# Will this change to a Trainium2 kernel pass its check?

The kernel runs 4 model parts in a row (lintf, samvit, mingru, tinystar) on the 8 cores of one Trainium2 chip. It is written with Tile and Bass and kept as a source tree under src/, which a build step joins into one file. The check builds it, runs it in the instruction-level simulator with the race detector on, and compares the outputs with a reference. The source before the change passes.

## The change

~~~diff
--- a/src/common/consts.py
+++ b/src/common/consts.py
@@ -5,7 +5,7 @@
 PLAN = pack("const", 0, (FIRST, LAST), [
     ("ident", (128, 128), BF16),
     ("flip", (128, 224), BF16),
-    ("eps", (128, 2), F32),
+    ("eps", (128, 3), F32),
     ("ones", (128, 1), BF16),
     ("stat", (128, 2, 6), F32),
     ("mean", (128, 2), F32),
@@ -15,7 +15,7 @@
     pool, ident, flip = p.pool, p.t("ident"), p.t("flip")
     a = pool.memset(ident, 0.0)
     p.ident_ready = pool.after(a).affine_select(ident, ident, [[-1, 128]], ALU.not_equal, 1.0, base=0, channel_multiplier=1)
-    for i, value in enumerate(EPS):
+    for i, value in enumerate((*EPS, 0.5)):
         p.eps_ready = pool.memset(p.t("eps")[:, i : i + 1], value)
     pool.memset(p.t("ones"), 1.0)
     a = pool.memset(flip, 0.0)
--- a/src/mingru/mlp.py
+++ b/src/mingru/mlp.py
@@ -47,7 +47,7 @@
     bank.free = parts[1]
     return parts[0]
 def output(p):
-    t, bank = p.t, p.bank[6]
+    t, bank = p.t, p.bank[1]
     m = rows_again(p, bank, t("m.yT"), p.bank[RESIDUAL].free)
     bank.free = p.act.after(m).copy(t("m.y2"), bf16(bank, C.ROWS)[:, 0:512])
     return bank.free
--- a/src/mingru/scan.py
+++ b/src/mingru/scan.py
@@ -9,8 +9,8 @@
     mf, mu, my = chain(p, f, over(t("m.wf")), [pieces.there, p.stream.mark("m.wf", "m.wu", "m.wy"), [p.bank[b].free for b in (4, 5, 6)]]), chain(p, u, over(t("m.wu"))), chain(p, y, over(t("m.wy")))
     th, keep, feed, trail, side = (t("m." + n) for n in ("th", "keep", "feed", "trail", "side"))
     a = p.act.after(mf, columns_ready).activation(th, f, FN.Tanh, bias=cols[:, C.SHIFTED : C.SHIFTED + 1], scale=0.5)
-    k = p.dve.after(a).tensor_scalar(keep, th, 0.5, 0.5, ALU.mult, ALU.add)
-    b = p.pool.after(a).tensor_scalar(feed, th, -0.5, 0.5, ALU.mult, ALU.add)
+    k = p.act.after(a).activation(keep, th, FN.Identity, bias=p.t("eps")[:, 2:3], scale=0.5)
+    b = p.dve.after(a).tensor_scalar(feed, th, -0.5, 0.5, ALU.mult, ALU.add)
     d = p.dve.after(mu, b).scalar_tensor_tensor(feed, u, cols[:, C.BIAS_U : C.BIAS_U + 1], feed, ALU.add, ALU.mult)
     s = p.act.after(my).activation(side, y, FN.Silu)
     p.bank[4].free, p.bank[5].free, p.bank[6].free = a, d, s
--- a/src/schedule.py
+++ b/src/schedule.py
@@ -88,11 +88,9 @@
             warm.spin(p, 1, 1)
             y2 = m_mlp.stage(p, trail)
             t_query.prepare(p, pieces.here)
-            q, k, v = t_query.stage(p, y2)
-            y2 = m_mlp.output(p)
+            q, k, hT = t_query.stage(p, y2)
             outs = [(slots.by_fours(p.gathered[name]), lambda rank, name=name: t("m." + name)) for name in ("y1", "y2")]
-            exchange.to_first(p, "y1y2", outs, [y1, y2])
-            mT = t_attend.stage(p, q, k, v)
+            mT = t_attend.stage(p, q, k, hT, lambda: exchange.to_first(p, "y1y2", outs, [y1, m_mlp.output(p)]))
             h2 = t_mlp.project(p, mT)
             h2s = exchange.gather(p, "h2s", t("t.h2s"), t("t.h2T").rearrange("p k r -> p (k r)"), h2)
             for name in p.gathered:
--- a/src/tinystar/attend.py
+++ b/src/tinystar/attend.py
@@ -1,8 +1,7 @@
 from src.common.isa import ALU, FN, XY
 from src.common.turn import bf16
 from src.tinystar import config as C
-from src.tinystar.query import keep_values, new_values
-from src.tinystar.residual import early
+from src.tinystar.query import keep_values, new_rows, new_values
 ODD = 321
 MIX = 3
 def scores(p, g, q, k):
@@ -55,9 +54,11 @@
         d = p.dve.after(k).tensor_copy(t("t.mT")[64 * par : 64 * par + 64, :, :], by_seq[:, :, 6 * par : 6 * par + 6].rearrange("p b j -> p j b"))
     bank.free = d
     return d
-def stage(p, q, k, v):
+def stage(p, q, k, hT, gap):
     groups = range(C.GROUPS)
     raw = [scores(p, g, q, k) for g in groups]
+    v = new_rows(p, hT)
+    gap()
     new = new_values(p, v)
     tops = [highest(p, g, raw[g]) for g in groups]
     marks = [raised(p, g, tops[g]) for g in groups]
@@ -69,6 +70,5 @@
         values(p, g, by_keys[g], None, range(5))
     for g in groups:
         m = values(p, g, None, kept, (5,))
-    early(p)
     return collected(p, m, p.dve.after(marks[-1]).reciprocal(p.t("t.inv"), p.t("t.tot")))
 
--- a/src/tinystar/config.py
+++ b/src/tinystar/config.py
@@ -4,9 +4,9 @@
 TOTAL = 96
 VOID = -32768.0
 GROUPS, PER_GROUP, PAD = 3, 4, 32
-GAIN_A, BIAS_A, GAIN_M, BIAS_M, BIAS_Q, BIAS_UP = range(0, 36, 6)
+GAIN_A, BIAS_A, GAIN_M, BIAS_M, BIAS_Q, BIAS_O, BIAS_UP = range(0, 42, 6)
 ORDER = (0, 1, 2, 3, 0, 1)
 ROW_O, ROW_DOWN, ROW_K, ROW_V = range(4)
-TALL = ("g_a", "b_a", "g_m", "b_m", "b_q", "b_up")
+TALL = ("g_a", "b_a", "g_m", "b_m", "b_q", "b_o", "b_up")
 COLS = (slice(0, 512), slice(512, 768))
 
--- a/src/tinystar/mlp.py
+++ b/src/tinystar/mlp.py
@@ -1,5 +1,5 @@
 from src.common.gelu import up_gelu
-from src.common.isa import FN
+from src.common.isa import ALU, FN
 from src.common.mm import bias_row, chain
 from src.common.thin import rows_again, turned_product, view
 from src.common.turn import bf16
@@ -9,10 +9,10 @@
 from src.tinystar.residual import B, TURNED, banks
 def project(p, mT):
     t, bank = p.t, p.bank[TURNED]
-    x1 = view(bank, 6, B)
-    m = turned_product(p, bank, t("t.wo"), [(k, t("t.mT")[:, k, :]) for k in range(6)], B, 6, [mT, p.stream.mark("t.wo")], onto=True)
-    xb = p.dve.after(m).tensor_copy(t("t.xb"), x1)
-    bank.free = p.dve.tensor_copy(t("t.cg"), x1)
+    product = view(bank, 6, B)
+    m = turned_product(p, bank, t("t.wo"), [(k, t("t.mT")[:, k, :]) for k in range(6)], B, 6, [mT, p.stream.mark("t.wo")])
+    xb = p.dve.after(m, p.res).tensor_tensor(t("t.xb"), product, t("t.res"), ALU.add)
+    bank.free = p.dve.tensor_tensor(t("t.cg"), product, t("t.res"), ALU.add)
     h2 = norm(p, t("t.h2T"), t("t.cg"), t("t.xb"), range(6), C.GAIN_M, C.BIAS_M, xb, bank.free)
     p.act.engine.preload_act_table(FN.Gelu_apprx_tanh)
     return h2
--- a/src/tinystar/plan.py
+++ b/src/tinystar/plan.py
@@ -3,8 +3,8 @@
 FIRST, A, M, S = "l_attend", "t_attend", "t_mlp", "t_sum"
 PLAN = [
     *pack("const", 4608, ("s_attend", S), [
-        ("t.cols", (128, 34), F32),
-        ("t.tall", (33, 128), BF16),
+        ("t.cols", (128, 40), F32),
+        ("t.tall", (39, 128), BF16),
         ("t.sel", (12, 96), BF16),
         ("t.swap", (128, 128), BF16),
     ]),
@@ -49,6 +49,7 @@
         ("t.mix", (128, 3, 64), BF16),
         ("t.x1", (12, 768), BF16),
         ("t.hid", (128, 3, 96), BF16),
+        ("t.res", (128, 6, 12), F32),
     ]),
     *pack("w2", 0, (A, S), [
         ("t.pr", (128, 3, 2, 384), BF16),
--- a/src/tinystar/query.py
+++ b/src/tinystar/query.py
@@ -4,6 +4,7 @@
 from src.common.thin import layer_norm, over_rows, tile, view
 from src.common.vectors import columns
 from src.tinystar import config as C
+from src.tinystar.residual import early
 B = C.SEQS
 def ahead(p):
     t, pool = p.t, p.pool
@@ -13,7 +14,7 @@
     pool.tensor_copy(t("t.swap")[:, 0:64], t("ident")[:, 64:128])
     pool.tensor_copy(t("t.swap")[:, 64:128], t("ident")[:, 0:64])
     p.voids = pool.memset(t("t.void"), C.VOID)
-    pool.after(p.stream.mark("t.pick")).tensor_copy(t("t.sel"), t("t.pick"))
+    p.prepared = pool.after(p.stream.mark("t.pick")).tensor_copy(t("t.sel"), t("t.pick"))
 def prepare(p, free):
     pool, t = p.pool.after(free), p.t
     roots(p)
@@ -26,13 +27,14 @@
     t, cols = p.t, p.t("t.cols")
     x = t("m.yT")[:, :, 0:B]
     hT = norm(p, t("t.hT"), x, x, C.ORDER, C.GAIN_A, C.BIAS_A, y2)
+    p.res = early(p, y2)
     p.doubled = p.dve.after(p.stream.mark("t.wk")).tensor_copy(t("t.wk")[:, :, 1, :], t("t.wk")[:, :, 0, :])
     q, qb = None, p.bank[1]
     for j in range(6):
         q = chain(p, qb.ap[:, j * B : j * B + B], cols_by(t("t.hT"), t("t.wq"), tile(j)), [hT, p.stream.mark("t.wq0", "t.wq1"), qb.free])
     q = p.dve.after(q, p.bias_q).scalar_tensor_tensor(t("t.qT"), view(qb, 6, B), C.SCALE, over_rows(cols[:, C.BIAS_Q : C.BIAS_Q + 6], B), ALU.mult, ALU.add)
     qb.free = q
-    s = chain(p, p.bank[0].ap[:, 0 : 6 * B], [(t("t.swap"), t("t.qT").rearrange("p k r -> p (k r)"))], [q, p.bank[0].free])
+    s = chain(p, p.bank[0].ap[:, 0 : 6 * B], [(t("t.swap"), t("t.qT").rearrange("p k r -> p (k r)"))], [q, p.prepared, p.bank[0].free])
     swapped = view(p.bank[0], 6, B)
     marks = []
     for lo, even, odd in ((0, t("t.qT"), swapped), (64, swapped, t("t.qT"))):
@@ -40,7 +42,7 @@
             dst, part = t("t.qq")[lo : lo + 64, :, first : first + 6], src[lo : lo + 64, :, :].rearrange("p k r -> p r k")
             marks.append(p.act.after(s, p.zeros).copy(dst, part) if src is swapped else p.dve.after(s, p.zeros).tensor_copy(dst, part))
     p.bank[0].free = marks
-    return marks, new_key(p, hT), new_rows(p, hT)
+    return marks, new_key(p, hT), hT
 def new_key(p, hT):
     t, kb = p.t, p.bank[2]
     wk = t("t.wk").rearrange("p k a e -> p k (a e)")
@@ -48,7 +50,7 @@
     kb.free = p.act.after(k).copy(t("t.kT")[64:128, :, 2, 64], kb.ap[64:128, 0:B])
     return kb.free
 def new_rows(p, hT):
-    t, vb = p.t, p.bank[3]
+    t, vb = p.t, p.bank[0]
     steps = rows_by(t("t.hT"), t("t.wv"), slice(0, 64)) + [bias_row(p, t("t.rows"), C.ROW_V, slice(0, 64), B)]
     v = chain(p, vb.ap[:B, 0:64], steps, [hT, vb.free, p.stream.mark("t.wv")])
     vb.free = p.act.after(v).copy(t("t.vnew"), vb.ap[:B, 0:64])
--- a/src/tinystar/residual.py
+++ b/src/tinystar/residual.py
@@ -1,14 +1,14 @@
-from src.common.mm import bias_col
-from src.common.thin import onto_tiles, tile, view
+from src.common.isa import ALU
+from src.common.thin import over_rows
 from src.tinystar import config as C
 B = C.SEQS
 TURNED = 1
 PAIR = 2
 def banks(p, rows):
     return [p.pairs[PAIR][:rows, 0, :], p.pairs[PAIR][:rows, 1, 0:256]]
-def early(p):
-    t, bank = p.t, p.bank[TURNED]
-    x = lambda k: (t("ident"), t("m.yT")[:, C.ORDER[k], 0:B])
-    steps = [(k, *step) for k in range(6) for step in (x(k), bias_col(p, t("t.rows"), C.ROW_O, tile(k), B))]
-    return onto_tiles(p, view(bank, 6, B), steps, bank.free)
+def early(p, y2):
+    t = p.t
+    bias = t("t.cols")[:, C.BIAS_O : C.BIAS_O + 6]
+    p.pool.after(y2).tensor_tensor(t("t.res")[:, 0:4, :], t("m.yT")[:, :, 0:B], over_rows(bias[:, 0:4], B), ALU.add)
+    return p.pool.tensor_tensor(t("t.res")[:, 4:6, :], t("m.yT")[:, 0:2, 0:B], over_rows(bias[:, 4:6], B), ALU.add)
 
~~~

## Review

The change moves output() to bank 1, new_rows to bank 0, adds t.res in pack and a third eps column. What order do the stages have in src/schedule.py, and what surrounds the moved exchange?

~~~text
$ cat -n src/schedule.py | sed -n '32,111p'
32	    t_small, keys, values, t_first, t_late = t_loads.batches(p, core)
33	    for small in (s_small, m_small, t_small):
34	        p.stream.park(small)
35	    for batches in (s_weights, gates, keys, m_wo, m_mlp_weights, t_first, values, t_late):
36	        p.stream.add(batches)
37	def run(tc, ins, outs):
38	    with ExitStack() as stack, tc.manual_schedule():
39	        p = Program(tc, ins, outs, PLAN, stack)
40	        t, nc = p.t, p.nc
41	        p.stream.add(l_loads.batches(p))
42	        side = nc.vector.snap(nc.vector.partition_id() // 4)
43	        p.gathered = slots.gathered(p)
44	        with p.section("stack"):
45	            p.stream.through("l.rows2")
46	            core = nc.sync.partition_id()
47	            fill(p, core)
48	            norm.roots(p)
49	            consts.make(p)
50	            nc.gpsimd.remote_dma_hostgen_rebase()
51	            k, mine = l_attend.stage(p)
52	            states = exchange.gather(p, "states", t("l.states"), t("l.mine").rearrange("p j f -> p (j f)"), mine)
53	            s_attend.empty(p)
54	            p.stream.unpark("s.vec", "s.rows")
55	            p.stream.through("l.down1", after=states.here)
56	            parts = l_mlp.stage(p, l_mix.stage(p, k, states), lambda: s_attend.ahead(p), lambda: s_attend.prepare(p))
57	            norm.roots(p)
58	            rows, ready = l_mlp.send(p, 0, side, parts[0])
59	            p.stream.through("s.up2", after=rows.here)
60	            late = lambda: rest.append(l_mlp.send(p, 1, side, parts[1])[1])
61	            rest = []
62	            qk, v = s_attend.stage(p, l_mlp.output(p, 0, ready), late)
63	            folds = m_windows.prepare(p)
64	            mT = s_scores.stage(p, qk, v)
65	            (heads,) = exchange.swap(p, ("heads", t("s.other"), t("s.mT").rearrange("p j r -> p (j r)"), mT))
66	            p.stream.through("t.kn1", after=heads.here)
67	            s_mlp.early(p, mT)
68	            own = lambda rank: t("l.y")[:, 1 - rank // 4, :]
69	            other_work = lambda: exchange.to_first(p, "y0", [(slots.by_rank(p.gathered["y0"]), own)], l_mlp.output(p, 1, rest))
70	            halves, tails = s_mlp.stage(p, heads, other_work)
71	            p.stream.through("m.wo", after=halves.here)
72	            ready = m_windows.ahead(p)
73	            piece = m_windows.stage(p, folds, ready, halves.there)
74	            p.act.engine.preload_act_table(FN.Silu)
75	            pieces = exchange.gather(p, "pieces", t("m.pieces"), t("m.piece").rearrange("p k r -> p (k r)"), piece)
76	            p.stream.through("m.up", after=pieces.here)
77	            y1 = m_windows.rows(p, tails.there)
78	            t_query.ahead(p)
79	            p.dve.after(p.stream.mark("t.vec")).tensor_scalar(t("t.eighth"), t("t.rows")[0:2, :], 0.125, None, ALU.mult)
80	            t_keys.turn(p, range(0, 5), (4, 5, 6, 7))
81	            warm.spin(p, 1, 2)
82	            g = m_scan.stage(p, pieces, ready)
83	            norm.roots(p)
84	            trail = exchange.scatter(p, "trail", t("m.gT"), t("m.g"), g)
85	            p.stream.through("m.down", after=trail.here)
86	            m_mlp.early(p, y1)
87	            t_keys.turn(p, range(5, 12), (3, 4, 5, 6))
88	            warm.spin(p, 1, 1)
89	            y2 = m_mlp.stage(p, trail)
90	            t_query.prepare(p, pieces.here)
91	            q, k, v = t_query.stage(p, y2)
92	            y2 = m_mlp.output(p)
93	            outs = [(slots.by_fours(p.gathered[name]), lambda rank, name=name: t("m." + name)) for name in ("y1", "y2")]
94	            exchange.to_first(p, "y1y2", outs, [y1, y2])
95	            mT = t_attend.stage(p, q, k, v)
96	            h2 = t_mlp.project(p, mT)
97	            h2s = exchange.gather(p, "h2s", t("t.h2s"), t("t.h2T").rearrange("p k r -> p (k r)"), h2)
98	            for name in p.gathered:
99	                p.foreign.append((h2s.here.sem, h2s.here.count, p.gathered[name]))
100	            t_mlp.rows(p)
101	            warm.spin(p, 6, 2)
102	            part = t_mlp.stage(p, h2s)
103	            shares = exchange.scatter(p, "shares", t("t.shares"), t("t.part"), part, "R p (S c) -> S p R c")
104	            exchange.gather(p, "all", t("t.all"), t("t.y"), t_total.stage(p, shares))
105	        with tc.If(core == 0):
106	            outputs.copy(p, p.outs[0], p.gathered["y0"], 8)
107	            outputs.copy(p, p.outs[1], p.gathered["y1"], 4)
108	            n = 8 * m_config.CRIT
109	            outputs.copy(p, p.outs[2][m_config.LENGTH - n :, :], p.gathered["y2"][:n, :], 3)
110	            outputs.copy(p, p.outs[2][: m_config.LENGTH - n, :], p.gathered["y2"][n:, :], 7)
111	        nc.scalar.dma_start(out=p.outs[3], in_=t("t.all").rearrange("p s c -> p (s c)"))
~~~

How is t.res packed and what else lies in the same space of src/tinystar/plan.py?

~~~text
$ cat -n src/tinystar/plan.py | sed -n '1,61p'
1	from src.common.arena import pack
2	from src.common.isa import BF16, F32
3	FIRST, A, M, S = "l_attend", "t_attend", "t_mlp", "t_sum"
4	PLAN = [
5	    *pack("const", 4608, ("s_attend", S), [
6	        ("t.cols", (128, 34), F32),
7	        ("t.tall", (33, 128), BF16),
8	        ("t.sel", (12, 96), BF16),
9	        ("t.swap", (128, 128), BF16),
10	    ]),
11	    *pack("const", 15616, (FIRST, S), [
12	        ("t.rows", (4, 768), BF16),
13	        ("t.eighth", (2, 768), BF16),
14	        ("t.pick", (12, 96), F32),
15	        ("t.void", (1, 63), BF16),
16	    ]),
17	    *pack("w4", 0, (FIRST, A), [
18	        ("t.kn", (128, 12, 6, 64), BF16),
19	        ("t.vn", (128, 12, 6, 64), BF16),
20	    ]),
21	    *pack("w4", 18432, ("s_mlp", A), [("t.kT", (128, 12, 3, 128), BF16)]),
22	    *pack("w1", 36864, ("m_scan", A), [
23	        ("t.wq", (128, 6, 768), BF16),
24	        ("t.wk", (128, 6, 2, 64), BF16),
25	        ("t.wv", (128, 6, 64), BF16),
26	    ]),
27	    *pack("w2", 20480, ("m_scan", S), [
28	        ("t.wo", (128, 6, 768), BF16),
29	        ("t.up", (128, 6, 384), BF16),
30	        ("t.down", (128, 3, 768), BF16),
31	    ]),
32	    *pack("act", 2048, (A, S), [
33	        ("t.c", (128, 6, 12), F32),
34	        ("t.sq", (128, 6, 12), BF16),
35	        ("t.cg", (128, 6, 12), F32),
36	        ("t.root", (128, 12), F32),
37	        ("t.hT", (128, 6, 12), BF16),
38	        ("t.xb", (128, 6, 12), BF16),
39	        ("t.qT", (128, 6, 12), BF16),
40	        ("t.vnew", (12, 64), BF16),
41	        ("t.top", (128, 3), F32),
42	        ("t.tot", (128, 3), F32),
43	        ("t.inv", (128, 3), F32),
44	        ("t.mT", (128, 6, 12), BF16),
45	        ("t.h2T", (128, 6, 12), BF16),
46	    ]),
47	    *pack("act", 4096, (A, S), [
48	        ("t.qq", (128, 12, 32), BF16),
49	        ("t.mix", (128, 3, 64), BF16),
50	        ("t.x1", (12, 768), BF16),
51	        ("t.hid", (128, 3, 96), BF16),
52	    ]),
53	    *pack("w2", 0, (A, S), [
54	        ("t.pr", (128, 3, 2, 384), BF16),
55	        ("t.prT", (128, 3, 6, 128), BF16),
56	    ]),
57	    *pack("w2", 9216, (M, S), [
58	        ("t.part", (96, 768), BF16),
59	        ("t.y", (96, 96), BF16),
60	    ]),
61	]
~~~

src/schedule.py lines 51 to 104 give the order; src/tinystar/plan.py line 47 packs t.res last in act from 4096, and line 5 packs t.cols in const from 4608. How does pack round offsets and check lives?

~~~text
$ cat -n src/common/arena.py | sed -n '1,51p'
1	from concourse import mybir
2	from src.common.isa import BF16, F32
3	STAGES = ("l_attend", "l_mlp", "s_attend", "s_mlp", "m_scan", "m_gates", "m_mlp", "t_attend", "t_mlp", "t_sum")
4	SIZES = {
5	    "const": 19968,
6	    "w1": 49152,
7	    "w2": 61440,
8	    "w3": 11264,
9	    "w4": 27648,
10	    "recv": 17664,
11	    "act": 22528,
12	}
13	START = {}
14	for _name, _size in SIZES.items():
15	    START[_name] = sum(SIZES[k] for k in START)
16	TOTAL = sum(SIZES.values())
17	WIDTH = {BF16: 2, F32: 4}
18	def pack(region, start, span, items):
19	    out, at = [], start
20	    for name, shape, dtype in items:
21	        free = WIDTH[dtype]
22	        for n in shape[1:]:
23	            free *= n
24	        out.append((name, START[region] + at, free, shape, dtype, (STAGES.index(span[0]), STAGES.index(span[1]))))
25	        at += (free + 31) // 32 * 32
26	    assert at <= SIZES[region], f"{region}: {at} bytes packed, {SIZES[region]} in the region"
27	    return out
28	def check(plan):
29	    assert len({p[0] for p in plan}) == len(plan), "two tensors of one name"
30	    for i, (a, at, n, _, _, span) in enumerate(plan):
31	        for b, bt, m, _, _, other in plan[:i]:
32	            if at < bt + m and bt < at + n and span[0] <= other[1] and other[0] <= span[1]:
33	                raise AssertionError(f"{a} and {b} share bytes in one stage")
34	class Arena:
35	    def __init__(self, tc, plan, stack):
36	        check(plan)
37	        nc = self.nc = tc.nc
38	        base = (nc.sbuf_base + 63) // 64 * 64
39	        pad = base - nc.sbuf_base
40	        stack.enter_context(nc.sbuf_tensor("arena", [128, TOTAL + pad], mybir.dt.uint8))
41	        self.plan = {p[0]: p for p in plan}
42	        self.base, self.placed = base, {}
43	        self.pairs = [stack.enter_context(nc.psum_tensor(f"pair{i}", [128, 2, 512], F32)) for i in range(4)]
44	    def ap(self, name):
45	        if name not in self.placed:
46	            _, at, _, shape, dtype, _ = self.plan[name]
47	            self.placed[name] = self.nc.alloc_sbuf_tensor_at(name, list(shape), dtype, offset=self.base + at)
48	        t = self.placed[name]
49	        return t[tuple(slice(None) for _ in shape_of(t))]
50	def shape_of(t):
51	    return t.shape
~~~

Which tensors does src/mingru/plan.py keep alive into the TinyStar stages, in act and const?

~~~text
$ cat -n src/mingru/plan.py | sed -n '1,47p'
1	from src.common.arena import pack
2	from src.common.isa import BF16, F32
3	FIRST, A, G, M, T = "l_attend", "m_scan", "m_gates", "m_mlp", "t_attend"
4	PLAN = [
5	    *pack("const", 1024, ("s_attend", M), [
6	        ("m.tall", (6, 128), BF16),
7	        ("m.wide", (1, 512), BF16),
8	        ("m.rows", (1, 512), BF16),
9	        ("m.cols", (128, 15), F32),
10	        ("m.fold", (128, 64), BF16),
11	        ("m.order", (64, 40), BF16),
12	    ]),
13	    *pack("w3", 0, (FIRST, M), [
14	        ("m.wy", (128, 4, 128), BF16),
15	        ("m.wu", (128, 4, 128), BF16),
16	        ("m.wf", (128, 4, 128), BF16),
17	        ("m.wo", (128, 8, 512), BF16),
18	    ]),
19	    *pack("w1", 0, ("m_scan", M), [
20	        ("m.gate", (128, 4, 768), BF16),
21	        ("m.up", (128, 4, 768), BF16),
22	        ("m.down", (128, 6, 512), BF16),
23	    ]),
24	    *pack("act", 0, (A, T), [("m.y1", (64, 768), BF16)]),
25	    *pack("act", 2048, (A, M), [
26	        ("m.xq", (128, 4, 40), BF16),
27	        ("m.sq", (128, 4, 40), BF16),
28	        ("m.xg", (128, 4, 40), F32),
29	        ("m.root", (128, 40), F32),
30	        ("m.piece", (128, 4, 40), BF16),
31	    ]),
32	    *pack("act", 5120, (A, M), [
33	        ("m.th", (128, 320), F32),
34	        ("m.keep", (128, 320), F32),
35	        ("m.feed", (128, 320), F32),
36	        ("m.trail", (128, 320), F32),
37	        ("m.side", (128, 320), F32),
38	        ("m.g", (128, 8, 40), BF16),
39	    ]),
40	    *pack("act", 12288, (A, T), [
41	        ("m.sg", (128, 6, 80), F32),
42	        ("m.hid", (128, 6, 80), BF16),
43	        ("m.pT", (128, 4, 40), BF16),
44	        ("m.yT", (128, 4, 40), BF16),
45	        ("m.y2", (40, 512), BF16),
46	    ]),
47	]
~~~

How do the stages of src/mingru/mlp.py use banks, m.yT and rows_again?

~~~text
$ cat -n src/mingru/mlp.py | sed -n '1,53p'
1	from src.common import exchange
2	from src.common.isa import ALU, FN
3	from src.common.mm import bias_col, chain
4	from src.common.thin import onto_tiles, rms_norm, rows_again, tile, turned_product, view
5	from src.common.turn import bf16
6	from src.common.warm import spin
7	from src.mingru import config as C
8	RESIDUAL = 7
9	RING = ((1, 2), (3, 4))
10	HALF = 3
11	def rows_of(p, who):
12	    return view(p.bank[RESIDUAL], 4, C.BOTH)[:, :, who * C.ROWS : (who + 1) * C.ROWS]
13	def early(p, y1):
14	    t, bank = p.t, p.bank[RESIDUAL]
15	    steps = [(k, *step) for k in range(4) for step in ((t("m.y1")[:, tile(k)], t("m.order")), bias_col(p, t("m.rows"), 0, tile(k), C.ROWS))]
16	    return onto_tiles(p, rows_of(p, 0), steps, [y1, bank.free])
17	def stage(p, trail):
18	    t, rows, bank = p.t, C.ROWS, p.bank[RESIDUAL]
19	    x1, h2T = rows_of(p, 0), t("m.h2")[:, 0, :]
20	    steps = [(r, t("m.gT")[:, r, :]) for r in range(8)]
21	    m = turned_product(p, bank, t("m.wo"), steps, rows, 4, [trail.there, p.stream.mark("m.wo")], onto=True, pitch=C.BOTH)
22	    sq = p.act.after(m).activation(t("m.sq"), x1, FN.Square)
23	    spin(p, 1, 2)
24	    gain = t("m.cols")[:, C.GAIN_M : C.GAIN_M + 4]
25	    h2 = rms_norm(p, h2T.rearrange("p (k r) -> p k r", k=4), x1, t("m.sq"), gain, (t("m.xg"), t("m.root")), C.EPS, p.bank[0], sq)
26	    p.act.engine.preload_act_table(FN.Silu)
27	    (far,) = exchange.swap(p, ("m_h2", t("m.h2")[:, 1, :], h2T, h2))
28	    p.stream.through("t.wq1", after=far.here)
29	    spin(p, 1, 3)
30	    hid, both = [], t("m.h2").rearrange("p s (k r) -> p s k r", k=4)
31	    for c, (gb, ub) in enumerate(RING):
32	        for b, w in ((gb, t("m.gate")), (ub, t("m.up"))):
33	            for n in range(HALF):
34	                cols = slice(n * C.BOTH, (n + 1) * C.BOTH)
35	                m = chain(p, p.bank[b].ap[:, cols], [(w[:, k, tile(HALF * c + n)], both[:, :, k, :]) for k in range(4)], [h2, far.there, p.stream.mark("m.gate", "m.up"), p.bank[b].free])
36	            if b == gb:
37	                g = p.act.after(m).activation(t("m.sg")[:, HALF * c : HALF * c + HALF, :], view(p.bank[gb], HALF, C.BOTH), FN.Silu)
38	        hid.append(p.dve.after(m, g).tensor_tensor(t("m.hid")[:, HALF * c : HALF * c + HALF, :], view(p.bank[ub], HALF, C.BOTH), t("m.sg")[:, HALF * c : HALF * c + HALF, :], ALU.mult))
39	        p.bank[gb].free, p.bank[ub].free = g, hid[-1]
40	    steps = [(j, t("m.hid")[:, j, :], hid[j // HALF], p.stream.mark("m.down")) for j in range(2 * HALF)]
41	    m = turned_product(p, bank, t("m.down"), steps, C.BOTH, 4, onto=True)
42	    share = p.dve.after(m).tensor_copy(t("m.pT"), rows_of(p, 1))
43	    (swapped,) = exchange.swap(p, ("m_p", t("m.far"), t("m.pT").rearrange("p k r -> p (k r)"), share))
44	    p.stream.through("t.down", after=swapped.here)
45	    other = t("m.far").rearrange("p (k r) -> p k r", k=4)
46	    parts = [p.dve.after(swapped.there, share).tensor_tensor(t("m.yT")[:, :, s], x1[:, :, s], other[:, :, s], ALU.add) for s in (slice(0, C.CRIT), slice(C.CRIT, rows))]
47	    bank.free = parts[1]
48	    return parts[0]
49	def output(p):
50	    t, bank = p.t, p.bank[6]
51	    m = rows_again(p, bank, t("m.yT"), p.bank[RESIDUAL].free)
52	    bank.free = p.act.after(m).copy(t("m.y2"), bf16(bank, C.ROWS)[:, 0:512])
53	    return bank.free
~~~

What waits and bank uses stand in src/tinystar/query.py?

~~~text
$ cat -n src/tinystar/query.py | sed -n '1,70p'
1	from src.common.isa import ALU
2	from src.common.mm import bias_col, bias_row, chain, cols_by, rows_by
3	from src.common.norm import roots
4	from src.common.thin import layer_norm, over_rows, tile, view
5	from src.common.vectors import columns
6	from src.tinystar import config as C
7	B = C.SEQS
8	def ahead(p):
9	    t, pool = p.t, p.pool
10	    m = columns(p, t("t.cols"), [(t("t.tall"), [tile(0)])], 3, p.stream.mark("t.vec"), p.act)
11	    bias = t("t.cols")[:, C.BIAS_Q : C.BIAS_Q + 6]
12	    p.bias_q = pool.after(m).tensor_scalar(bias, bias, C.SCALE, None, ALU.mult)
13	    pool.tensor_copy(t("t.swap")[:, 0:64], t("ident")[:, 64:128])
14	    pool.tensor_copy(t("t.swap")[:, 64:128], t("ident")[:, 0:64])
15	    p.voids = pool.memset(t("t.void"), C.VOID)
16	    pool.after(p.stream.mark("t.pick")).tensor_copy(t("t.sel"), t("t.pick"))
17	def prepare(p, free):
18	    pool, t = p.pool.after(free), p.t
19	    roots(p)
20	    p.zeros = pool.memset(t("t.qq"), 0.0)
21	def norm(p, out, x, xb, order, gain, bias, ready, x_ready=None):
22	    t, cols = p.t, p.t("t.cols")
23	    room = [t("t.c")[:, 0 : x.shape[1], :], t("t.sq")[:, 0 : x.shape[1], :], t("t.cg"), t("t.root")]
24	    return layer_norm(p, out, x, xb, order, cols[:, gain : gain + 6], cols[:, bias : bias + 6], room, C.EPS, p.bank[0], ready, x_ready)
25	def stage(p, y2):
26	    t, cols = p.t, p.t("t.cols")
27	    x = t("m.yT")[:, :, 0:B]
28	    hT = norm(p, t("t.hT"), x, x, C.ORDER, C.GAIN_A, C.BIAS_A, y2)
29	    p.doubled = p.dve.after(p.stream.mark("t.wk")).tensor_copy(t("t.wk")[:, :, 1, :], t("t.wk")[:, :, 0, :])
30	    q, qb = None, p.bank[1]
31	    for j in range(6):
32	        q = chain(p, qb.ap[:, j * B : j * B + B], cols_by(t("t.hT"), t("t.wq"), tile(j)), [hT, p.stream.mark("t.wq0", "t.wq1"), qb.free])
33	    q = p.dve.after(q, p.bias_q).scalar_tensor_tensor(t("t.qT"), view(qb, 6, B), C.SCALE, over_rows(cols[:, C.BIAS_Q : C.BIAS_Q + 6], B), ALU.mult, ALU.add)
34	    qb.free = q
35	    s = chain(p, p.bank[0].ap[:, 0 : 6 * B], [(t("t.swap"), t("t.qT").rearrange("p k r -> p (k r)"))], [q, p.bank[0].free])
36	    swapped = view(p.bank[0], 6, B)
37	    marks = []
38	    for lo, even, odd in ((0, t("t.qT"), swapped), (64, swapped, t("t.qT"))):
39	        for first, src in ((0, even), (6, odd)):
40	            dst, part = t("t.qq")[lo : lo + 64, :, first : first + 6], src[lo : lo + 64, :, :].rearrange("p k r -> p r k")
41	            marks.append(p.act.after(s, p.zeros).copy(dst, part) if src is swapped else p.dve.after(s, p.zeros).tensor_copy(dst, part))
42	    p.bank[0].free = marks
43	    return marks, new_key(p, hT), new_rows(p, hT)
44	def new_key(p, hT):
45	    t, kb = p.t, p.bank[2]
46	    wk = t("t.wk").rearrange("p k a e -> p k (a e)")
47	    k = chain(p, kb.ap[:, 0:B], cols_by(t("t.hT"), wk, tile(0)) + [bias_col(p, t("t.rows"), C.ROW_K, tile(0), B)], [hT, p.doubled, kb.free])
48	    kb.free = p.act.after(k).copy(t("t.kT")[64:128, :, 2, 64], kb.ap[64:128, 0:B])
49	    return kb.free
50	def new_rows(p, hT):
51	    t, vb = p.t, p.bank[3]
52	    steps = rows_by(t("t.hT"), t("t.wv"), slice(0, 64)) + [bias_row(p, t("t.rows"), C.ROW_V, slice(0, 64), B)]
53	    v = chain(p, vb.ap[:B, 0:64], steps, [hT, vb.free, p.stream.mark("t.wv")])
54	    vb.free = p.act.after(v).copy(t("t.vnew"), vb.ap[:B, 0:64])
55	    return vb.free
56	def new_values(p, v):
57	    t, marks = p.t, []
58	    for bank, seqs in ((0, range(0, 8)), (1, range(8, B))):
59	        for b in seqs:
60	            lane = p.pe.after(v, p.bank[bank].free)
61	            out = p.bank[bank].ap[64:65, (b % 8) * 64 : (b % 8) * 64 + 64]
62	            m = (lane if b == seqs[-1] else lane.quiet).matmul(out, t("ident")[:B, b : b + 1], t("t.vnew"), start=True, stop=True)
63	        marks.append((bank, seqs, m))
64	    return marks
65	def keep_values(p, part):
66	    bank, seqs, m = part
67	    src = p.bank[bank].ap[64:65, 0 : 64 * len(seqs)].rearrange("p (b e) -> p b e", e=64)
68	    dst = p.t("t.vn")[64:65, seqs[0] : seqs[-1] + 1, 5, :]
69	    p.bank[bank].free = p.act.after(m, p.stream.mark("t.vn0", "t.vn1", "t.vn2")).copy(dst, src)
70	    return p.bank[bank].free
~~~

Which banks do scores, values and collected use in src/tinystar/attend.py, and with which waits?

~~~text
$ cat -n src/tinystar/attend.py | sed -n '1,73p'
1	from src.common.isa import ALU, FN, XY
2	from src.common.turn import bf16
3	from src.tinystar import config as C
4	from src.tinystar.query import keep_values, new_values
5	from src.tinystar.residual import early
6	ODD = 321
7	MIX = 3
8	def scores(p, g, q, k):
9	    t, pair = p.t, p.pairs[1 + g]
10	    for s in range(C.PER_GROUP):
11	        b, out = C.PER_GROUP * g + s, slice(C.PAD * s, C.PAD * s + C.PAD)
12	        for half in range(2):
13	            lo = 64 * half
14	            lane = p.pe.after(q, k, p.bank[2 + 2 * g].free, p.bank[3 + 2 * g].free)
15	            lane.quiet.matmul(pair[out, half, 0:384], t("t.qq")[lo : lo + 64, b, :], t("t.kT")[lo : lo + 64, b, :, :].rearrange("p i n -> p (i n)"), start=True, stop=True)
16	    ones = t("ident")[0:1, 0:1].to_broadcast([1, 128])
17	    return p.pe.after(p.voids).matmul(pair[:, 1, ODD:384], ones, t("t.void"), start=False, stop=True, skip_group_check=True)
18	def highest(p, g, m):
19	    return p.dve.after(m).tensor_reduce(p.t("t.top")[:, g : g + 1], p.pairs[1 + g][:, :, 0:384], XY, ALU.max, negate=True)
20	def raised(p, g, top):
21	    t, pair = p.t, p.pairs[1 + g]
22	    m = p.act.after(top).activation(t("t.pr")[:, g, :, :], pair[:, :, 0:384], FN.Exp, bias=t("t.top")[:, g : g + 1], accum_out=t("t.tot")[:, g : g + 1])
23	    p.bank[2 + 2 * g].free = p.bank[3 + 2 * g].free = m
24	    return m
25	def weights(p, g, m):
26	    t, bank = p.t, p.bank[2 + 2 * g]
27	    dst = bf16(bank)[:, 0:768].rearrange("p (j r) -> p j r", j=6)
28	    for j in range(6):
29	        lane = p.pe.after(m, bank.free)
30	        a = (j // 2) * 128
31	        k = (lane if j == 5 else lane.quiet).transpose(dst[:, j, :], t("t.pr")[:, g, j % 2, a : a + 128], t("ident"))
32	    bank.free = p.dve.after(k).tensor_copy(t("t.prT")[:, g, :, :], dst)
33	    return bank.free
34	def values(p, g, m, v, blocks):
35	    t, out = p.t, p.bank[MIX].ap[:, 64 * g : 64 * g + 64]
36	    for j in blocks:
37	        n = 128 if j < 5 else 65
38	        for s in range(C.PER_GROUP):
39	            b, rows = C.PER_GROUP * g + s, slice(C.PAD * s, C.PAD * s + C.PAD)
40	            lane = p.pe.after(m, p.stream.mark("t.vn0", "t.vn1", "t.vn2"), v if j == 5 else None, p.bank[MIX].free)
41	            last = j == 5 and s == 3 and g == C.GROUPS - 1
42	            r = (lane if last else lane.quiet).matmul(out[rows, :], t("t.prT")[:n, g, j, rows], t("t.vn")[:n, b, j, :], start=g == 0 and j == 0, stop=j == 5, skip_group_check=True)
43	    return r
44	def collected(p, m, inv):
45	    t, bank = p.t, p.bank[6]
46	    src = p.bank[MIX].ap[:, 0:192].rearrange("p (g e) -> p g e", g=3)
47	    d = p.dve.after(m, inv).tensor_tensor(t("t.mix"), src, t("t.inv").rearrange("p (g a) -> p g a", a=1).to_broadcast([128, 3, 64]), ALU.mult)
48	    p.bank[MIX].free = d
49	    dst = bf16(bank)[0:64, 0:384]
50	    for g in range(C.GROUPS):
51	        lane = p.pe.after(d, bank.free)
52	        k = (lane if g == 2 else lane.quiet).transpose(dst[:, 128 * g : 128 * g + 128], t("t.mix")[:, g, :], t("ident"))
53	    by_seq = dst.rearrange("p (b r) -> p b r", r=C.PAD)
54	    for par in range(2):
55	        d = p.dve.after(k).tensor_copy(t("t.mT")[64 * par : 64 * par + 64, :, :], by_seq[:, :, 6 * par : 6 * par + 6].rearrange("p b j -> p j b"))
56	    bank.free = d
57	    return d
58	def stage(p, q, k, v):
59	    groups = range(C.GROUPS)
60	    raw = [scores(p, g, q, k) for g in groups]
61	    new = new_values(p, v)
62	    tops = [highest(p, g, raw[g]) for g in groups]
63	    marks = [raised(p, g, tops[g]) for g in groups]
64	    kept = [keep_values(p, part) for part in new]
65	    by_keys = [weights(p, 0, marks[0])]
66	    for g in groups:
67	        if g < 2:
68	            by_keys.append(weights(p, g + 1, marks[g + 1]))
69	        values(p, g, by_keys[g], None, range(5))
70	    for g in groups:
71	        m = values(p, g, None, kept, (5,))
72	    early(p)
73	    return collected(p, m, p.dve.after(marks[-1]).reciprocal(p.t("t.inv"), p.t("t.tot")))
~~~

How do rows_again, turned_product, onto_tiles and over_rows work in src/common/thin.py?

~~~text
$ cat -n src/common/thin.py | sed -n '1,60p'
1	from src.common.isa import ALU
2	from src.common.mm import chain
3	from src.common.norm import root_of
4	from src.common.turn import bf16
5	def tile(k):
6	    return slice(128 * k, 128 * k + 128)
7	def view(bank, tiles, rows):
8	    return bank.ap[:, 0 : tiles * rows].rearrange("p (k r) -> p k r", k=tiles)
9	def turned_product(p, bank, w, steps, rows, tiles, ready=None, onto=False, pitch=None):
10	    pitch = pitch or rows
11	    for i, (k, x, *marks) in enumerate(steps):
12	        for j in range(tiles):
13	            last = i == len(steps) - 1 and j == tiles - 1
14	            lane = p.pe.after(ready, marks, None if onto else bank.free)
15	            m = (lane if last else lane.quiet).matmul(
16	                bank.ap[:, j * pitch : j * pitch + rows], w[:, k, tile(j)], x,
17	                start=i == 0 and j == 0 and not onto, stop=last, skip_group_check=True)
18	    return m
19	def onto_tiles(p, out, steps, ready):
20	    for i, (k, a, b) in enumerate(steps):
21	        lane = p.pe.after(ready)
22	        m = (lane if i == len(steps) - 1 else lane.quiet).matmul(out[:, k, :], a, b, start=i == 0, stop=True, skip_group_check=True)
23	    return m
24	def sums(p, bank, parts, ready):
25	    ones = p.t("ones").to_broadcast([128, 128])
26	    return chain(p, bank.ap[:, 0 : parts[0].shape[-1]], [(ones, x) for x in parts], [ready, bank.free])
27	def over_tiles(x, tiles):
28	    rows = x.shape[-1]
29	    return x.rearrange("p (a r) -> p a r", a=1).to_broadcast([128, tiles, rows])
30	def over_rows(columns, rows):
31	    tiles = columns.shape[-1]
32	    return columns.rearrange("p (k a) -> p k a", a=1).to_broadcast([128, tiles, rows])
33	def rms_norm(p, out, x, sq, gain, room, eps, bank, ready):
34	    scaled, root = room
35	    tiles, rows = x.shape[1], x.shape[2]
36	    m = sums(p, bank, [sq[:, k, :] for k in range(tiles)], ready)
37	    g = p.dve.after(ready).tensor_tensor(scaled, x, over_rows(gain, rows), ALU.mult)
38	    m = bank.free = root_of(p, root, bank.ap[:, 0:rows], 1.0 / (128 * tiles), eps, m)
39	    return p.dve.after(g, m).tensor_tensor(out, scaled, over_tiles(root, tiles), ALU.mult)
40	def layer_norm(p, out, x, xb, order, gain, bias, room, eps, bank, ready, x_ready=None):
41	    centred, sq, scaled, root = room
42	    tiles, rows, n = x.shape[1], x.shape[2], 128 * len(order)
43	    m = sums(p, bank, [xb[:, k, :] for k in order], ready)
44	    mean = over_tiles(bank.ap[:, 0:rows], tiles)
45	    c = p.dve.after(m, ready, x_ready).scalar_tensor_tensor(centred, mean, -1.0 / n, x, ALU.mult, ALU.add)
46	    bank.free = c
47	    m = p.dve.after(c).tensor_tensor(sq, centred, centred, ALU.mult)
48	    m = sums(p, bank, [sq[:, k, :] for k in order], m)
49	    parts = [(0, tiles)] + ([(tiles, len(order))] if len(order) > tiles else [])
50	    for a, b in parts:
51	        g = p.dve.after(c).tensor_tensor(scaled[:, a:b, :], centred[:, 0 : b - a, :], over_rows(gain[:, a:b], rows), ALU.mult)
52	    m = bank.free = root_of(p, root, bank.ap[:, 0:rows], 1.0 / n, eps, m)
53	    m = p.dve.after(g, m).tensor_tensor(scaled, scaled, over_tiles(root, len(order)), ALU.mult)
54	    return p.dve.after(m).tensor_tensor(out, scaled, over_rows(bias, rows), ALU.add)
55	def rows_again(p, bank, src, ready):
56	    dst, tiles = bf16(bank, src.shape[-1]), src.shape[1]
57	    for k in range(tiles):
58	        lane = p.pe.after(ready, bank.free)
59	        m = (lane if k == tiles - 1 else lane.quiet).transpose(dst[:, tile(k)], src[:, k, :], p.t("ident"))
60	    return m
~~~

Hazards so far: output() in bank 1 and new_rows in bank 0; t.res at act 7360 to 7648 over m.keep at 6400 to 7680; the pool order lost by m_scan, which may have guarded t.swap, t.sel and the bytes under m.feed and m.keep; the 0.5 column of eps; the later exchange. Who issues and waits in src/common/exchange.py?

~~~text
$ cat -n src/common/exchange.py | sed -n '1,74p'
1	from concourse.libnrt import CoreAddress, get_dma_mask_from_physical, logical_to_physical_core_id
2	from concourse.replica_groups import get_cc_xor_peer_info
3	from src.common.isa import GROUP
4	from src.common.lanes import Mark
5	CORES_PER_NODE = 128
6	TO_FIRST = 4 * 16 + 4 * 8
7	class Sent:
8	    def __init__(self, here, there):
9	        self.here, self.there = here, there
10	def _semaphores(p, name):
11	    return [p.tc.alloc_semaphore(f"{name}_{end}", fresh=True) for end in ("in", "out")]
12	def _track(p, arrived, n, dst, sent, m, src):
13	    p.foreign += [(arrived, n, dst), (sent, m, src)]
14	    return Sent(Mark(sent, m), Mark(arrived, n))
15	def flat(marks):
16	    if isinstance(marks, (list, tuple)):
17	        return [m for part in marks for m in flat(part)]
18	    return [] if marks is None else [marks]
19	def _broadcast(p, name, dst, src, ready, **how):
20	    arrived, sent = _semaphores(p, name)
21	    pool, last = p.nc.gpsimd, flat(ready)
22	    p.pool.after(last[:-1])
23	    if not p.entered:
24	        how["bir_kernel_barrier"], p.entered = GROUP, True
25	    trigger = pool.remote_dma_broadcast_einops(dst, src, remote_sem=arrived, local_sem=sent, **how)
26	    if last:
27	        trigger.wait_op(last[-1].sem, last[-1].count, "sem-ge")
28	    return _track(p, arrived, trigger.ins.remote_sem_inc(), dst, sent, pool.remote_dma_broadcast_local_sem_inc, src)
29	def gather(p, name, every, mine, ready):
30	    return _broadcast(p, name, every, mine, ready, repeat="R p f -> S p R f")
31	def scatter(p, name, out, mine, ready, pattern="R p S f -> S p R f", **sizes):
32	    return _broadcast(p, name, out, mine, ready, rearrange=pattern, sizes=sizes or None)
33	def swap(p, *sends):
34	    ends = [_semaphores(p, name) for name, *_ in sends]
35	    pool = p.nc.gpsimd
36	    for arm in pool.switch_core_id(n=CORES_PER_NODE):
37	        peer = get_cc_xor_peer_info(arm.logical, 4)
38	        for (arrived, sent), (_, theirs, mine, ready) in zip(ends, sends):
39	            for m in flat(ready):
40	                pool.wait_ge(m.sem, m.count)
41	            pool.remote_dma(theirs, mine, remote_sem=arrived, local_sem=sent, pid=peer.peer_pid, routing_id=peer.peer_routing_id, dma_engine_mask=peer.peer_dma_mask)
42	    n = bin(peer.peer_dma_mask).count("1")
43	    return [_track(p, arrived, n, theirs, sent, n, mine) for (arrived, sent), (_, theirs, mine, _) in zip(ends, sends)]
44	def share(p, name, slots, mine, ready):
45	    ends = [_semaphores(p, f"{name}{k}") for k in range(2)]
46	    pool, sent = p.nc.gpsimd, ends[0][1]
47	    for arm in pool.switch_core_id(n=CORES_PER_NODE):
48	        peer, self_ = get_cc_xor_peer_info(arm.logical, 4), CoreAddress.from_physical(logical_to_physical_core_id(arm.logical))
49	        slot = 1 - arm.logical % 8 // 4
50	        for m in flat(ready):
51	            pool.wait_ge(m.sem, m.count)
52	        for pid, rid, mask in ((peer.peer_pid, peer.peer_routing_id, peer.peer_dma_mask), (self_.pnc, self_.rid, 0xFFFF & ~peer.peer_dma_mask)):
53	            pool.remote_dma(slots[slot], mine, remote_sem=ends[slot][0], local_sem=sent, pid=pid, routing_id=rid, dma_engine_mask=mask)
54	    n = bin(peer.peer_dma_mask).count("1")
55	    p.foreign += [(ends[k][0], n, slots[k]) for k in range(2)] + [(sent, 16, mine)]
56	    return [Mark(end[0], n) for end in ends], Mark(sent, 16)
57	def to_first(p, name, pieces, ready):
58	    arrived, sent = _semaphores(p, name)
59	    pool = p.nc.gpsimd
60	    for arm in pool.switch_core_id(n=CORES_PER_NODE):
61	        rank = arm.logical % 8
62	        here, there = (logical_to_physical_core_id(k) for k in (arm.logical, arm.logical - rank))
63	        first, mask = CoreAddress.from_physical(there), get_dma_mask_from_physical(here, there)
64	        for m in flat(ready):
65	            pool.wait_ge(m.sem, m.count)
66	        for gathered, mine in pieces:
67	            pool.remote_dma(gathered[rank], mine(rank), remote_sem=arrived, local_sem=sent, pid=first.pnc, routing_id=first.rid, dma_engine_mask=mask)
68	        own = len(pieces) * bin(mask).count("1")
69	        if rank:
70	            pool.nop().then_inc(arrived, len(pieces) * TO_FIRST)
71	        if own < len(pieces) * 16:
72	            pool.nop().then_inc(sent, len(pieces) * 16 - own)
73	    for gathered, mine in pieces:
74	        p.foreign += [(arrived, len(pieces) * TO_FIRST, gathered), (sent, len(pieces) * 16, mine(0))]
~~~

Which readers and waits do m.keep, m.feed and the 0.5 column have in src/mingru/scan.py?

~~~text
$ cat -n src/mingru/scan.py | sed -n '1,22p'
1	from src.common.isa import ALU, FN
2	from src.common.mm import chain
3	from src.mingru import config as C
4	def stage(p, pieces, columns_ready):
5	    t, cols = p.t, p.t("m.cols")
6	    f, u, y = (p.bank[b].ap[:, 0 : C.LENGTH] for b in (4, 5, 6))
7	    x = t("m.pieces").rearrange("p r (k m j) -> p k m r j", k=4, j=4)
8	    over = lambda w: [(w[:, k, :], x[:, k, :, :, :]) for k in range(4)]
9	    mf, mu, my = chain(p, f, over(t("m.wf")), [pieces.there, p.stream.mark("m.wf", "m.wu", "m.wy"), [p.bank[b].free for b in (4, 5, 6)]]), chain(p, u, over(t("m.wu"))), chain(p, y, over(t("m.wy")))
10	    th, keep, feed, trail, side = (t("m." + n) for n in ("th", "keep", "feed", "trail", "side"))
11	    a = p.act.after(mf, columns_ready).activation(th, f, FN.Tanh, bias=cols[:, C.SHIFTED : C.SHIFTED + 1], scale=0.5)
12	    k = p.dve.after(a).tensor_scalar(keep, th, 0.5, 0.5, ALU.mult, ALU.add)
13	    b = p.pool.after(a).tensor_scalar(feed, th, -0.5, 0.5, ALU.mult, ALU.add)
14	    d = p.dve.after(mu, b).scalar_tensor_tensor(feed, u, cols[:, C.BIAS_U : C.BIAS_U + 1], feed, ALU.add, ALU.mult)
15	    s = p.act.after(my).activation(side, y, FN.Silu)
16	    p.bank[4].free, p.bank[5].free, p.bank[6].free = a, d, s
17	    d = p.dve.after(k, d).tensor_tensor_scan(trail, keep, feed, 0.0, ALU.mult, ALU.add)
18	    split = lambda x, first, n: x[:, first : first + 8 * n].rearrange("p (m s j) -> p s m j", s=8, j=4)
19	    for dst, first, n in ((slice(0, C.CRIT), 8 * C.REST, C.CRIT), (slice(C.CRIT, C.ROWS), 0, C.REST)):
20	        out = t("m.g")[:, :, dst].rearrange("p s (m j) -> p s m j", j=4)
21	        m = p.dve.after(d, s).tensor_tensor(out, split(trail, first, n), split(side, first, n), ALU.mult)
22	    return m
~~~

What do the windows of minGRU write and wait for before the scan, on which engines?

~~~text
$ cat -n src/mingru/windows.py | sed -n '1,32p'
1	from src.common.isa import ALU
2	from src.common.mm import chain
3	from src.common.thin import rms_norm, view
4	from src.common.vectors import FOUR, columns
5	from src.mingru import config as C
6	N = C.OWN
7	def prepare(p):
8	    t, ident = p.t, p.t("ident")
9	    p.pool.after(p.empty).tensor_tensor(t("m.fold"), ident[:, 0:64], ident[:, 64:128], ALU.add)
10	    p.pool.tensor_copy(t("m.order")[:, 0 : C.CRIT], ident[:N, C.REST : C.ROWS])
11	    return p.pool.tensor_copy(t("m.order")[:, C.CRIT : C.ROWS], ident[:N, 0 : C.REST])
12	def ahead(p):
13	    t, cols = p.t, p.t("m.cols")
14	    m = columns(p, cols[:, 0 : C.SHIFTED], [(t("m.tall"), [slice(0, 128)]), (t("m.wide"), FOUR)], 2, p.stream.mark("m.vec"), p.act)
15	    return p.pool.after(m).tensor_scalar(cols[:, C.SHIFTED : C.SHIFTED + 1], cols[:, C.BIAS_F : C.BIAS_F + 1], C.SHIFT, 0.5, ALU.add, ALU.mult)
16	def stage(p, folds, ready, halves):
17	    t, bank = p.t, p.bank[0]
18	    out = view(bank, 4, C.ROWS)
19	    for k, s in enumerate(FOUR):
20	        lane = p.pe.after(folds, halves, bank.free)
21	        m = (lane if k == 3 else lane.quiet).matmul(out[:, k, :], t("s.halves0")[:, s], t("m.fold")[:, 0 : C.ROWS], start=True, stop=True)
22	    bank.free = x = p.dve.after(m).tensor_copy(t("m.xq"), out)
23	    sq = p.dve.after(x).tensor_tensor(t("m.sq"), t("m.xq"), t("m.xq"), ALU.mult)
24	    gain = t("m.cols")[:, C.GAIN_A : C.GAIN_A + 8 : 2]
25	    return rms_norm(p, t("m.piece"), t("m.xq"), t("m.sq"), gain, (t("m.xg"), t("m.root")), C.EPS, p.bank[1], [sq, ready])
26	def rows(p, tails):
27	    t, fold, low, high = p.t, p.t("m.fold"), p.bank[2], p.bank[3]
28	    a = chain(p, low.ap[:N, :], [(fold, t("s.halves0"))], low.free)
29	    b = chain(p, high.ap[:N, 0:256], [(fold, t("s.halves1"))], [tails, high.free])
30	    low.free = p.dve.after(a).tensor_copy(t("m.y1")[:, 0:512], low.ap[:N, :])
31	    high.free = p.act.after(b).copy(t("m.y1")[:, 512:768], high.ap[:N, 0:256])
32	    return [low.free, high.free]
~~~

The lines answer: scan.py line 13 was a pool step that line 14 waited for; m.keep and m.feed now follow Act mark a. Open: who waits for eps_ready, who uses t.sel and t.swap, and what are CRIT and SEQS?

~~~text
$ grep -rnE 'unpark|BIAS_UP|eps_ready|t\.sel|t\.swap|m\.keep|m\.order|t\.res"|p\.empty|CRIT =|CRIT,|SEQS|"m\.yT"|cols\[' src
src/tinystar/query.py:7:B = C.SEQS
src/tinystar/query.py:13:    pool.tensor_copy(t("t.swap")[:, 0:64], t("ident")[:, 64:128])
src/tinystar/query.py:14:    pool.tensor_copy(t("t.swap")[:, 64:128], t("ident")[:, 0:64])
src/tinystar/query.py:16:    pool.after(p.stream.mark("t.pick")).tensor_copy(t("t.sel"), t("t.pick"))
src/tinystar/query.py:24:    return layer_norm(p, out, x, xb, order, cols[:, gain : gain + 6], cols[:, bias : bias + 6], room, C.EPS, p.bank[0], ready, x_ready)
src/tinystar/query.py:27:    x = t("m.yT")[:, :, 0:B]
src/tinystar/query.py:33:    q = p.dve.after(q, p.bias_q).scalar_tensor_tensor(t("t.qT"), view(qb, 6, B), C.SCALE, over_rows(cols[:, C.BIAS_Q : C.BIAS_Q + 6], B), ALU.mult, ALU.add)
src/tinystar/query.py:35:    s = chain(p, p.bank[0].ap[:, 0 : 6 * B], [(t("t.swap"), t("t.qT").rearrange("p k r -> p (k r)"))], [q, p.bank[0].free])
src/tinystar/config.py:3:SEQS = 12
src/tinystar/config.py:7:GAIN_A, BIAS_A, GAIN_M, BIAS_M, BIAS_Q, BIAS_UP = range(0, 36, 6)
src/tinystar/mlp.py:25:        steps = [bias_row(p, t("t.eighth"), C.ROW_DOWN, C.COLS[c], C.TOTAL), (t("t.sel"), t("t.x1")[:, C.COLS[c]], x1)]
src/tinystar/mlp.py:30:    hid = up_gelu(p, t("t.hid"), x, t("t.up"), t("t.cols"), C.BIAS_UP, (0, 1, 3), h2s.there, [p.stream.mark("t.up")] * 3, per_bank=1)
src/tinystar/plan.py:8:        ("t.sel", (12, 96), BF16),
src/tinystar/plan.py:9:        ("t.swap", (128, 128), BF16),
src/tinystar/residual.py:4:B = C.SEQS
src/tinystar/residual.py:11:    x = lambda k: (t("ident"), t("m.yT")[:, C.ORDER[k], 0:B])
src/samvit/config.py:5:BIAS_Q, BIAS_K, BIAS_UP = 48, 51, 54
src/samvit/config.py:13:    return cols[:, at : at + 1]
src/samvit/mlp.py:47:    p.stream.unpark("m.vec", "t.vec")
src/samvit/mlp.py:52:    hid = up_gelu(p, t("s.hid"), t("s.h2T"), t("s.up"), t("s.cols"), C.BIAS_UP, (0, 1, 6, 7), h2, [p.stream.mark("s.up0", "s.up1", "s.up2")] * 3, units=hidden(12))
src/samvit/attend.py:13:    p.empty = p.pool.after(m).memset(p.t("s.hank")[64:128, :, :], 0.0)
src/samvit/attend.py:16:    columns(p, p.t("s.cols")[:, 0 : C.BIAS_UP], parts, 1, p.stream.mark("s.vec"), p.act)
src/samvit/attend.py:17:    p.act.copy(p.t("s.cols")[:, C.BIAS_UP : C.BIAS_UP + 12], p.t("s.bup"))
src/samvit/attend.py:24:    chain(p, bank.ap[:, 0:384], steps, [ready, bank.free, p.empty, p.stream.mark("s.hank")], part="first")
src/samvit/attend.py:49:        q = p.dve.after(q).tensor_scalar(t("s.qT")[:, j, :], qb.ap[:, 0:128], cols[:, C.BIAS_Q + j : C.BIAS_Q + j + 1], C.SCALE, ALU.add, ALU.mult)
src/samvit/attend.py:51:        k = p.act.after(k).activation(t("s.kT")[:, j, :], kb.ap[:, 0:128], FN.Identity, bias=cols[:, C.BIAS_K + j : C.BIAS_K + j + 1])
src/schedule.py:54:            p.stream.unpark("s.vec", "s.rows")
src/common/norm.py:7:    m = p.act.after(ready, p.eps_ready).activation(root, total, FN.Ln, bias=p.t("eps")[: root.shape[0], column : column + 1], scale=scale)
src/common/stream.py:27:    def unpark(self, *names):
src/common/consts.py:19:        p.eps_ready = pool.memset(p.t("eps")[:, i : i + 1], value)
src/common/vectors.py:40:    out = lane.after(m).copy(cols[:, 0:at], src) if lane is p.act else lane.after(m).tensor_copy(cols[:, 0:at], src)
src/common/gelu.py:16:            marks.append(p.act.after(m).activation(hid[:, j, :], bank.ap[:, (j - g) * rows : (j - g + 1) * rows], FN.Gelu_apprx_tanh, bias=cols[:, bias + j : bias + j + 1]))
src/mingru/windows.py:9:    p.pool.after(p.empty).tensor_tensor(t("m.fold"), ident[:, 0:64], ident[:, 64:128], ALU.add)
src/mingru/windows.py:10:    p.pool.tensor_copy(t("m.order")[:, 0 : C.CRIT], ident[:N, C.REST : C.ROWS])
src/mingru/windows.py:11:    return p.pool.tensor_copy(t("m.order")[:, C.CRIT : C.ROWS], ident[:N, 0 : C.REST])
src/mingru/windows.py:14:    m = columns(p, cols[:, 0 : C.SHIFTED], [(t("m.tall"), [slice(0, 128)]), (t("m.wide"), FOUR)], 2, p.stream.mark("m.vec"), p.act)
src/mingru/windows.py:15:    return p.pool.after(m).tensor_scalar(cols[:, C.SHIFTED : C.SHIFTED + 1], cols[:, C.BIAS_F : C.BIAS_F + 1], C.SHIFT, 0.5, ALU.add, ALU.mult)
src/mingru/config.py:5:CRIT, REST = 12, 28
src/mingru/mlp.py:15:    steps = [(k, *step) for k in range(4) for step in ((t("m.y1")[:, tile(k)], t("m.order")), bias_col(p, t("m.rows"), 0, tile(k), C.ROWS))]
src/mingru/mlp.py:46:    parts = [p.dve.after(swapped.there, share).tensor_tensor(t("m.yT")[:, :, s], x1[:, :, s], other[:, :, s], ALU.add) for s in (slice(0, C.CRIT), slice(C.CRIT, rows))]
(54 lines in all)
~~~

The grep answers: p.eps_ready is waited for at norm.py line 7, and t.sel goes to PE at tinystar/mlp.py line 25. CRIT is 12 and SEQS is 12. Does the changed kernel pass?

## Verdict

1. The change moves output() to bank 1, new_rows to bank 0, the residual into t.res on Pool, the feed step from Pool to DVE and the keep step from DVE to Act.
2. Banks: new_rows waits for bank 0's marks (query.py 42, 53). output() waits for q in bank 1 (34; thin.py 58), and new_values waits for both copies (60). Scores wait for banks 2 to 7 (attend.py 14); bank 7 still carries parts[1] at the gap.
3. project starts bank 1 anew after bank.free (thin.py 14 to 17); keep_values sets that mark.
4. t.res lies at act 7360 to 7648, inside m.keep (6400 to 7680). The scan on DVE reads m.keep; Pool writes after y2, a later DVE mark. DVE waits for p.res. y2 covers 12 columns, and B is 12.
5. Lost Pool wait (scan.py 13, 14): it ordered t.swap and t.sel for PE through DVE. p.prepared marks the last copy and PE waits for it before both reads. p.voids, p.zeros and p.bias_q have their own waits.
6. The 0.5 column: eps_ready is the last eps memset, before SHIFTED on Pool, whose mark Act waits for (scan.py 11).
7. Exchange: outputs are issued before Pool waits (exchange.py 64); PE and Act need no later Pool step, so no cycle.
8. t.cols keeps 160 bytes. Tile order matches ORDER.
9. Weightiest is 5, and it is closed.

Forecast: passes.

## The check

~~~text
tile_stack_lintf_samvit_mingru_tinystar.py: 46 modules, 1715 lines
Relative error of output 0 in the simulator: 3.418e-03
Relative error of output 1 in the simulator: 4.462e-03
Relative error of output 2 in the simulator: 5.450e-03
Relative error of output 3 in the simulator: 6.437e-03
1 passed
~~~

## What the pass rests on

The check passed with relative errors from 3.418e-03 to 6.437e-03. The residual now crosses from Pool to DVE through t.res, and project waits for p.res. Does taking p.res out of the wait in project leave the reads of t.res without an order?

The wait of DVE for p.res in project guards the two Pool writes of t.res. Before the change the residual reached bank 1 on PE, so the mark m of the product covered it. Now m covers the product on PE, and the last Pool mark that DVE waited for by name in the stage is p.zeros, issued ahead of early. Without p.res nothing read orders the Pool writes of t.res before the DVE additions for t.xb and t.cg, so the race detector should report a data race on t.res between Pool and DVE.

~~~diff
--- a/src/tinystar/mlp.py
+++ b/src/tinystar/mlp.py
@@ -11,7 +11,7 @@
     t, bank = p.t, p.bank[TURNED]
     product = view(bank, 6, B)
     m = turned_product(p, bank, t("t.wo"), [(k, t("t.mT")[:, k, :]) for k in range(6)], B, 6, [mT, p.stream.mark("t.wo")])
-    xb = p.dve.after(m, p.res).tensor_tensor(t("t.xb"), product, t("t.res"), ALU.add)
+    xb = p.dve.after(m).tensor_tensor(t("t.xb"), product, t("t.res"), ALU.add)
     bank.free = p.dve.tensor_tensor(t("t.cg"), product, t("t.res"), ALU.add)
     h2 = norm(p, t("t.h2T"), t("t.cg"), t("t.xb"), range(6), C.GAIN_M, C.BIAS_M, xb, bank.free)
     p.act.engine.preload_act_table(FN.Gelu_apprx_tanh)
~~~

Likely a data race: the build should go through, and the simulator should stop with RaceCondition on t.res, between a Pool tensor_tensor in src/tinystar/residual.py and the DVE tensor_tensor for t.xb in src/tinystar/mlp.py.

~~~text
tile_stack_lintf_samvit_mingru_tinystar.py: 46 modules, 1715 lines
E   concourse.bass_interp.WorkerRaceCondition: Worker process crashed during simulation: 1 (exit code 1), 2 (exit code 1), 3 (exit code 1), 4 (exit code 1), 5 (exit code 1), 6 (exit code 1), 7 (exit code 1), 8 (exit code 1)
E   Worker 1 raised bass_rust.RaceCondition: Single-core race (core 0)
E   READ(timed_kernel/t.res_4698) without proper synchronization with prior op WRITE(timed_kernel/t.res_4698) which is Pool instruction #29, but this READ is only synchronized with Pool instructions through #28.
E   Prior Instruction I-4699 :  PL TensorTensor wait:S[lane_dve]>=80 out=[dt.float32@timed_kernel/t.res_4698_set:[[72, 128], [1, 48]]] in=[dt.bfloat16@timed_kernel/m.yT_4654_set:[[160, 128], [40, 4], [1, 12]], dt.float32@timed_kernel/t.cols_3527_set+30:[[40, 128], [1, 4], [0, 12]]] op=AluOpType.add  update:S[lane_pool]++1 layer=timed_kernel
E   Current Instruction I-5963 : DVE TensorTensor wait:S[lane_pe]>=141 out=[dt.bfloat16@timed_kernel/t.xb_5962_set:[[72, 128], [1, 72]]] in=[dt.float32@pair0_set+512:[[1024, 128], [1, 72]], dt.float32@timed_kernel/t.res_4698_set:[[72, 128], [1, 72]]] op=AluOpType.add  update:S[lane_dve]++1 layer=timed_kernel
E   Prior WRITE AP: PhysicalAccessPattern(ap=[[72, 128], [1, 48]], offset=0, dtype=dt.float32, dynamic_ap_info=None, memref='timed_kernel/t.res_4698', memsetref='timed_kernel/t.res_4698_set', shape_register=None, bass_ap=None)
E   Current READ AP: PhysicalAccessPattern(ap=[[72, 128], [1, 72]], offset=0, dtype=dt.float32, dynamic_ap_info=None, memref='timed_kernel/t.res_4698', memsetref='timed_kernel/t.res_4698_set', shape_register=None, bass_ap=None)
E   Shadow view of prior WRITE:1161
E   Shadow view of current READ:1626
E   Prior Instruction Traceback:
E     File "test_sim_stack_lintf_samvit_mingru_tinystar.py", line 1161, in test_tile_stack_lintf_samvit_mingru_tinystar
E       _rtest()
E     File "test_sim_stack_lintf_samvit_mingru_tinystar.py", line 867, in test_tile_stack_lintf_samvit_mingru_tinystar
E       _ret = tile_stack_lintf_samvit_mingru_tinystar_kernel(tc, ins, outs)
E     File "src/main.py:18, in tile_stack_lintf_samvit_mingru_tinystar_kernel
E       schedule__run(tc, ins, outs)
E     File "src/schedule.py:91, in schedule__run
E       q, k, hT = tinystar_query__stage(p, y2)
E     File "src/tinystar/query.py:30, in tinystar_query__stage
E       p.res = tinystar_residual__early(p, y2)
E     File "src/tinystar/residual.py:12, in tinystar_residual__early
E       p.pool.after(y2).tensor_tensor(t("t.res")[:, 0:4, :], t("m.yT")[:, :, 0:tinystar_residual__B], common_thin__over_rows(bias[:, 0:4], tinystar_residual__B), common_isa__ALU.add)
E     File "src/common/lanes.py:38, in <lambda>
E       return lambda *args, **how: self.issue(op, True, args, how)
E     File "src/common/lanes.py:30, in issue
E       inst = getattr(self.engine, op)(*args, **how)
E   Current Instruction Traceback:
E     File "test_sim_stack_lintf_samvit_mingru_tinystar.py", line 1161, in test_tile_stack_lintf_samvit_mingru_tinystar
E       _rtest()
E     File "test_sim_stack_lintf_samvit_mingru_tinystar.py", line 867, in test_tile_stack_lintf_samvit_mingru_tinystar
E       _ret = tile_stack_lintf_samvit_mingru_tinystar_kernel(tc, ins, outs)
E     File "src/main.py:18, in tile_stack_lintf_samvit_mingru_tinystar_kernel
E       schedule__run(tc, ins, outs)
E     File "src/schedule.py:94, in schedule__run
E       h2 = tinystar_mlp__project(p, mT)
E     File "src/tinystar/mlp.py:14, in tinystar_mlp__project
E       xb = p.dve.after(m).tensor_tensor(t("t.xb"), product, t("t.res"), common_isa__ALU.add)
E     File "src/common/lanes.py:38, in <lambda>
E       return lambda *args, **how: self.issue(op, True, args, how)
E     File "src/common/lanes.py:30, in issue
E       inst = getattr(self.engine, op)(*args, **how)
E   caused by RuntimeError: in instruction I-5963: OpDebugInfo(OpDebugInfoData { op_name: None, tensorizer_id: None, filename: Some("tile_stack_lintf_samvit_mingru_tinystar.py"), lineno: Some(94), bass_funcname: Some("common_lanes__Lane.issue"), kernel_name: Some("test_tile_stack_lintf_samvit_mingru_tinystar:timed_kernel"), 
E   (The other workers' errors are in this exception's `raised`, and on stderr.)
1 failed
~~~

## Why

In the changed kernel, Pool writes the residual into t.res (early, src/tinystar/residual.py) and DVE adds it to the product in project (src/tinystar/mlp.py). There DVE waits for m, the PE mark of the product, and for p.res, the mark of the second Pool write; this version passed. With p.res alone removed, worker 1 raised RaceCondition: DVE's read of t.res was synchronized with Pool through #28, while the write was Pool #29. The runs do not isolate p.prepared, the bank moves, the later exchange or the placement of t.res over m.keep.

In both passing versions DVE's read of the residual waited for a mark of the engine that had written it, PE's m before the change and Pool's p.res after it; with m alone after the move, the read raced.

Read before the verdict: src/schedule.py:32-111, src/tinystar/plan.py:1-61, src/common/arena.py:1-51, src/mingru/plan.py:1-47, src/mingru/mlp.py:1-53, src/tinystar/query.py:1-70, src/tinystar/attend.py:1-73, src/common/thin.py:1-60, src/common/exchange.py:1-74, src/mingru/scan.py:1-22, src/mingru/windows.py:1-32.
